# Will this change to a Trainium2 kernel pass its check?

The kernel runs 3 model parts in a row (mamba780, stable3, mt5d) on the 8 cores of one Trainium2 chip. It is written with Tile and Bass and kept as a source tree under src/, which a build step joins into one file. The check builds it, runs it in the instruction-level simulator with the race detector on, and compares the outputs with a reference. The source before the change passes.

## The change

~~~diff
--- a/src/mamba780/load.py
+++ b/src/mamba780/load.py
@@ -12,16 +12,18 @@
         (p.dt_bias, p.dt_bias[:], spread(get(ins, "dt_bias")[:])),
         (p.a_log, p.a_log[:], spread(get(ins, "a_log")[:])),
     ]
+def pair(p, ins):
+    return [(p.w_pair, p.w_pair[:], get(ins, "w_u").rearrange("(p k) c -> p k c", k=c.KT)[:, :, c.INNER:])]
 def late(p, ins, pid):
     return [
         (p.taps, p.taps[:, :c.OWN], get(ins, "taps")[:, bass.ds(pid * c.OWN, c.OWN)]),
         (p.skip, p.skip[:], spread(get(ins, "skip")[:])),
         (p.x_own, p.x_own[:], get(ins, "x")[:, bass.ds(pid * c.OUT, c.OUT)]),
     ]
+def gate(g, p, ins, at):
+    at.w_z = g.stream.load(p.w_z, p.w_z[:], ins["mamba780_w_z"].rearrange("(p k) c -> p k c", k=c.KT))
 def weights(g, p, ins, at, pid):
     u = ins["mamba780_w_u"].rearrange("(p k) c -> p k c", k=c.KT)
-    at.w_pair = g.stream.load(p.w_pair, p.w_pair[:], u[:, :, c.INNER:])
-    at.w_z = g.stream.load(p.w_z, p.w_z[:], ins["mamba780_w_z"].rearrange("(p k) c -> p k c", k=c.KT))
     at.w_val = g.stream.load(p.w_val, p.w_val[:], u[:, :, bass.ds(pid * c.OWN, c.OWN)])
     at.w_o = g.stream.load(p.w_o, p.w_o[:], ins["mamba780_w_o"].rearrange("(j p) c -> p j c", p=128))
 
--- a/src/mt5d/source.py
+++ b/src/mt5d/source.py
@@ -33,7 +33,7 @@
     def values(self):
         g, p = self.g, self.p
         nc, pe, act = g.nc, g.pe, g.act
-        ps = g.arena.bank(7)[:, :c.MT * c.OWN].rearrange("p (m c) -> p m c", m=c.MT)
+        ps = g.arena.bank(1)[:, :c.MT * c.OWN].rearrange("p (m c) -> p m c", m=c.MT)
         for m in range(c.MT):
             for kt in range(c.KT):
                 last = nc.tensor.matmul(ps[:, m, :], p.mt[:, kt, 128 * m:128 * m + 128], p.wcv[:, kt, :], start=kt == 0, stop=kt == c.KT - 1)
@@ -41,5 +41,5 @@
         nc.scalar.wait_ge(pe.sem, done)
         for i, cols in enumerate((slice(0, 64), slice(64, 96))):
             act.up(nc.scalar.copy(p.cv[:, :, i, cols], ps[:, :, cols]))
-        g.finished(p.mt, p.wcv, p.cv, g.arena.pairs[3])
+        g.finished(p.mt, p.wcv, p.cv, g.arena.pairs[0])
 
--- a/src/schedule.py
+++ b/src/schedule.py
@@ -23,9 +23,11 @@
     nc = g.nc
     with g.section("mamba in"):
         at.x = g.stream.vectors("m_x", nc.scalar, [(m.x, m.x[:], ins["mamba780_x"][:, :])])
+        at.w_pair = g.stream.vectors("m_pair", nc.scalar, m_load.pair(m, ins))
         at.early = g.stream.vectors("m_early", nc.scalar, m_load.early(m, ins))
         at.rows = g.stream.vectors("rows", nc.scalar, g.vectors.loads)
         at.pid = nc.sync.partition_id()
+        m_load.gate(g, m, ins, at)
         at.late = g.stream.vectors("m_late", nc.sync, m_load.late(m, ins, at.pid))
         m_load.weights(g, m, ins, at, at.pid)
         s_load.cache(g, s.k, ins["stable3_k_past"], range(1))
@@ -103,17 +105,18 @@
         softmax.powers(g, s, at, 2)
         softmax.weights(g, s, at, 2)
         nc.sync.wait_ge(g.pe.sem, at.scored)
-        g.stream.flight = 3
         t_load.rows(g, ins, "mem", t.mem)
+        for n in range(sc.THIRDS):
+            values.values(g, s, at, v_loads, n)
+        nc.sync.wait_ge(g.pe.sem, g.pe.n)
+        g.stream.flight = 4
         for names, tiles in ((("w_q", "w_k", "w_v"), (t.wq, t.wk, t.wv)), (("w_ck", "w_cv", "w_cq"), (t.wck, t.wcv, t.wcq))):
             t_load.heads(g, ins, at.pid, names, tiles)
+        t_load.out_weights(g, ins, "w_o", t.wo)
         s_load.rest_weights(g, s, ins, at.pid)
-        t_load.out_weights(g, ins, "w_o", t.wo)
         t_load.out_weights(g, ins, "w_co", t.wco)
         for name, tile in (("w_gate", t.wg), ("w_up", t.wu), ("w_down", t.wd)):
             t_load.rows(g, ins, name, tile)
-        for n in range(sc.THIRDS):
-            values.values(g, s, at, v_loads, n)
         values.new_weights(g, s, at)
         values.finish(g, s, at)
     x.gather(s.every[:, :32 * sc.B].rearrange("p (r h b) -> p r h b", r=8, h=sc.HEADS), s.mix[:], "R p h b -> S p R h b")
@@ -125,9 +128,9 @@
         span = slice(0, sc.HEAD_OUT)
         out.add(g, s.y_head, s.x_head, 2, span, out.multiply(g, s, s.wo_head, 2, span))
     x.gather(t.x[:], s.y_head[:], "R p c -> S p R c")
-    with g.section("rest out"):
-        for bank, span in ((4, slice(0, sc.MID_OUT)), (5, slice(sc.MID_OUT, sc.REST_OUT))):
-            out.add(g, s.y_rest, s.x_rest, bank, span, out.multiply(g, s, s.wo_rest, bank, span))
+    with g.section("source keys"):
+        src.keys(0)
+        src.keys(1)
     return src
 def decoder(g, s, t, at, x, ins, outs, src):
     nc = g.nc
@@ -136,14 +139,12 @@
         t_norm.norm(g, t, at, t.x, 0)
         own_attention.projections(g, t, at)
         own_attention.scores(g, t, at)
-        src.keys(0)
+        src.values()
         own_attention.mix(g, t, at)
-    x.gather(t.rests[:], s.y_rest[:], "R p c -> S p R c")
     x.gather(every1, t.mix[:], "R p t -> S p R t")
-    with g.section("source keys"):
-        src.keys(1)
-        src.values()
-        warm(g, 5, 2)
+    with g.section("clock a"):
+        warm(g, 7, 13)
+    mid, tail = slice(0, sc.MID_OUT), slice(sc.MID_OUT, sc.REST_OUT)
     with g.section("cross attention"):
         halves = add_out.add_out(g, t, at, t.every1, t.wo, t.x, t.x1)
         t_norm.norm(g, t, at, t.x1, 1, halves)
@@ -151,17 +152,21 @@
         t_norm.spread(g, t, at)
         t_norm.queries(g, t, at, q, 3)
         cross_attention.scores(g, t, at)
+        done = out.multiply(g, s, s.wo_rest, 2, mid)
         cross_attention.softmax(g, t, at)
         cross_attention.mix(g, t, at)
+        out.add(g, s.y_rest, s.x_rest, 2, mid, done)
     x.gather(every2, t.cmix[:], "R p t -> S p R t")
-    with g.section("clock b"):
-        warm(g, 7, 13)
-    with g.section("forward"):
+    with g.section("cross out"):
+        done = out.multiply(g, s, s.wo_rest, 7, tail)
         halves = add_out.add_out(g, t, at, t.every2, t.wco, t.x1, t.x2)
         for half in halves:
             nc.sync.wait_ge(*half)
         g.stream.vectors("t_own", nc.sync, [(t.x2_own, t.x2_own[:], t.x2[:, bass.ds(at.pid * 96, 96)])], t.x2)
-        t_norm.norm(g, t, at, t.x2, 2, halves)
+        out.add(g, s.y_rest, s.x_rest, 7, tail, done)
+    x.gather(t.rests[:], s.y_rest[:], "R p c -> S p R c")
+    with g.section("forward"):
+        t_norm.norm(g, t, at, t.x2, 2)
         switch(g, EXP_TANH)
         forward.hidden(g, t, at)
         t_norm.spread(g, t, at)
~~~

## Review

The diff moves source values from PSUM bank 7 to bank 1, before own attention's mix, and rests and stream loads are reordered. How does src/mt5d/source.py order its PSUM banks and its waits before the matmuls?

~~~text
$ cat -n src/mt5d/source.py | sed -n '1,50p'
1	from src.common.arena import BF16
2	from src.mt5d import config as c
3	class Source:
4	    def __init__(self, g, p):
5	        self.g, self.p, self.count, self.free = g, p, 0, {}
6	    def turn(self, engines):
7	        g, p = self.g, self.p
8	        nc, pe, act, dve = g.nc, g.pe, g.act, g.dve
9	        for letter in engines:
10	            kt, side = self.count, self.count % 2
11	            ps = g.arena.bank(6 + side, BF16)[:, :c.MEM]
12	            if side in self.free:
13	                nc.tensor.wait_ge(*self.free[side])
14	            for m in range(c.MT):
15	                last = nc.tensor.transpose(ps[:, 128 * m:128 * m + 128], p.mem[:, m, 128 * kt:128 * kt + 128], g.consts.ident[:])
16	            done = pe.up(last)
17	            count, engine, copy = (act, nc.scalar, nc.scalar.copy) if letter == "A" else (dve, nc.vector, nc.vector.tensor_copy)
18	            engine.wait_ge(pe.sem, done)
19	            self.free[side] = count.sem, count.up(copy(p.mt[:, kt, :], ps))
20	            self.count += 1
21	        g.finished(p.mem, p.mt, g.consts.ident, g.arena.pairs[3])
22	    def keys(self, half):
23	        g, p = self.g, self.p
24	        nc, pe, act = g.nc, g.pe, g.act
25	        ps = g.arena.bank(half)[:, :c.MEM // 2]
26	        cols = slice(c.MEM // 2 * half, c.MEM // 2 * (half + 1))
27	        for kt in range(c.KT):
28	            last = nc.tensor.matmul(ps, p.wck[:, kt, :], p.mt[:, kt, cols], start=kt == 0, stop=kt == c.KT - 1)
29	        done = pe.up(last)
30	        nc.scalar.wait_ge(pe.sem, done)
31	        act.up(nc.scalar.copy(p.ckt[:, cols], ps))
32	        g.finished(p.mt, p.wck, p.ckt, g.arena.pairs[0])
33	    def values(self):
34	        g, p = self.g, self.p
35	        nc, pe, act = g.nc, g.pe, g.act
36	        ps = g.arena.bank(7)[:, :c.MT * c.OWN].rearrange("p (m c) -> p m c", m=c.MT)
37	        for m in range(c.MT):
38	            for kt in range(c.KT):
39	                last = nc.tensor.matmul(ps[:, m, :], p.mt[:, kt, 128 * m:128 * m + 128], p.wcv[:, kt, :], start=kt == 0, stop=kt == c.KT - 1)
40	        done = pe.up(last)
41	        nc.scalar.wait_ge(pe.sem, done)
42	        for i, cols in enumerate((slice(0, 64), slice(64, 96))):
43	            act.up(nc.scalar.copy(p.cv[:, :, i, cols], ps[:, :, cols]))
44	        g.finished(p.mt, p.wcv, p.cv, g.arena.pairs[3])
~~~

Source.values starts its matmuls at line 39 with no wait of its own, and its only wait is the scalar engine's at line 41. The PSUM bank in line 36 comes from g.arena. How does the schedule order the stream loads around its first hunk?

~~~text
$ cat -n src/schedule.py | sed -n '1,80p'
1	from types import SimpleNamespace
2	from concourse import mybir
3	import concourse.bass as bass
4	from src.common import consts
5	from src.common.clock import warm
6	from src.common.tables import EXP_TANH, LOG_EXP, switch
7	from src.mamba780 import conv, decay, finish, gate, links, mix
8	from src.mamba780 import load as m_load
9	from src.mamba780 import norm as m_norm
10	from src.mt5d import add_out, cross_attention, forward, own_attention, prepare, source
11	from src.mt5d import load as t_load
12	from src.mt5d import norm as t_norm
13	from src.stable3 import config as sc
14	from src.stable3 import keys, masks, out, project, queries, scores, softmax, values
15	from src.stable3 import load as s_load
16	from src.stable3 import norm as s_norm
17	Engine = mybir.EngineType
18	ORDERED = {Engine.PE, Engine.Activation, Engine.DVE, Engine.Pool}
19	INT32 = mybir.dt.int32
20	def by_core(columns):
21	    return columns.rearrange("t (r c) -> t r c", r=8)
22	def mamba(g, m, s, t, at, x, ins, outs, turns):
23	    nc = g.nc
24	    with g.section("mamba in"):
25	        at.x = g.stream.vectors("m_x", nc.scalar, [(m.x, m.x[:], ins["mamba780_x"][:, :])])
26	        at.early = g.stream.vectors("m_early", nc.scalar, m_load.early(m, ins))
27	        at.rows = g.stream.vectors("rows", nc.scalar, g.vectors.loads)
28	        at.pid = nc.sync.partition_id()
29	        at.late = g.stream.vectors("m_late", nc.sync, m_load.late(m, ins, at.pid))
30	        m_load.weights(g, m, ins, at, at.pid)
31	        s_load.cache(g, s.k, ins["stable3_k_past"], range(1))
32	        g.stream.vectors("s_vectors", nc.sync, s_load.vectors(s, ins))
33	        s_load.cache(g, s.k, ins["stable3_k_past"], range(1, 12))
34	        switch(g, LOG_EXP)
35	        at.ready = consts.build(g)
36	        at.cleared = links.clear(g, m)
37	        queries.clear(g, s)
38	        masks.masks(g, s, at)
39	        conv.diagonals(g, m, at, range(3, 5), at.early, 7)
40	        m_norm.norm(g, m, at)
41	        decay.steps(g, m, at)
42	        switch(g, EXP_TANH)
43	        conv.diagonals(g, m, at, range(0, 3), at.late, 6)
44	        at.pair = conv.conv(g, m, at, m.w_pair, at.w_pair, (3, 2), (4, 5))
45	        decay.fade(g, m, at)
46	        at.vectors = g.vectors.turn(g, at.rows, 7)
47	        gate.gate(g, m, at)
48	        links.links(g, m, at)
49	        conv.skips(g, m, at)
50	        at.val = conv.conv(g, m, at, m.w_val, at.w_val, (0, 3), (6, 7))
51	        links.weighted(g, m, at)
52	        mix.mix(g, m, at)
53	        mix.parts(g, m, at)
54	        switch(g, LOG_EXP)
55	    x.deal(m.every[:].bitcast(INT32), m.mine[:].bitcast(INT32), "R p S c -> S p R c")
56	    with g.section("turn a"):
57	        turns.turn("ADADADADADADAD")
58	    with g.section("mamba out"):
59	        finish.finish(g, m, at)
60	    x.gather(m.y0[:], m.y[:], "R p c -> S p R c")
61	    nc.gpsimd.dma_start(out=by_core(outs[0][:, :]), in_=m.y0[:])
62	    with g.section("turn b"):
63	        turns.turn("ADADADA")
64	def stable(g, m, s, t, at, x, ins, outs, turns):
65	    nc = g.nc
66	    with g.section("attention"):
67	        own = s_load.residual(g, s, m.y0, nc.gpsimd.partition_id())
68	        s_norm.stats(g, s, at, m.y0)
69	        nc.sync.wait_ge(g.dve.sem, at.arrived)
70	        weights = s_load.projections(g, s, ins)
71	        turns.turn("DA")
72	        s_norm.norm(g, s, at, m.y0)
73	        turns.turn("ADA")
74	        project.project(g, s, at, range(0, 1), weights)
75	        turns.turn("DA")
76	        project.project(g, s, at, range(1, 2), weights)
77	        turns.turn("DA")
78	        project.project(g, s, at, range(2, 5), weights)
79	        v_loads = s_load.cache(g, s.v, ins["stable3_v_past"], range(8))
80	        nc.sync.wait_ge(*own)
~~~

The hunks past line 80 move source.keys, source.values, the rest output and the gather into t.rests. What stands before and after each moved statement in the remaining lines?

~~~text
$ cat -n src/schedule.py | sed -n '81,160p'
81	        nc.sync.wait_ge(g.pe.sem, at.h_read)
82	        v_loads += s_load.cache(g, s.v, ins["stable3_v_past"], range(8, 11))
83	        s_load.head_weights(g, s, ins, at.pid)
84	        v_loads += s_load.cache(g, s.v, ins["stable3_v_past"], range(11, 12))
85	        values.clear(g, s, at)
86	        project.turn(g, s, at, 0)
87	        queries.queries(g, s, at)
88	        scores.scores(g, s, at, turns, 0)
89	        scored = [at.scored]
90	        project.turn(g, s, at, 1)
91	        project.product(g, s, at)
92	        softmax.new_scores(g, s, at)
93	        scores.rows(g, s, at, 0, scored[0])
94	        scores.scores(g, s, at, turns, 1)
95	        scored.append(at.scored)
96	        scores.scores(g, s, at, turns, 2)
97	        softmax.powers(g, s, at, 0)
98	        scores.rows(g, s, at, 1, scored[1])
99	        softmax.weights(g, s, at, 0)
100	        softmax.powers(g, s, at, 1)
101	        scores.rows(g, s, at, 2, at.scored)
102	        softmax.weights(g, s, at, 1)
103	        softmax.powers(g, s, at, 2)
104	        softmax.weights(g, s, at, 2)
105	        nc.sync.wait_ge(g.pe.sem, at.scored)
106	        g.stream.flight = 3
107	        t_load.rows(g, ins, "mem", t.mem)
108	        for names, tiles in ((("w_q", "w_k", "w_v"), (t.wq, t.wk, t.wv)), (("w_ck", "w_cv", "w_cq"), (t.wck, t.wcv, t.wcq))):
109	            t_load.heads(g, ins, at.pid, names, tiles)
110	        s_load.rest_weights(g, s, ins, at.pid)
111	        t_load.out_weights(g, ins, "w_o", t.wo)
112	        t_load.out_weights(g, ins, "w_co", t.wco)
113	        for name, tile in (("w_gate", t.wg), ("w_up", t.wu), ("w_down", t.wd)):
114	            t_load.rows(g, ins, name, tile)
115	        for n in range(sc.THIRDS):
116	            values.values(g, s, at, v_loads, n)
117	        values.new_weights(g, s, at)
118	        values.finish(g, s, at)
119	    x.gather(s.every[:, :32 * sc.B].rearrange("p (r h b) -> p r h b", r=8, h=sc.HEADS), s.mix[:], "R p h b -> S p R h b")
120	    src = source.Source(g, t)
121	    with g.section("source"):
122	        prepare.prepare(g, t)
123	        src.turn("ADADAD")
124	    with g.section("head out"):
125	        span = slice(0, sc.HEAD_OUT)
126	        out.add(g, s.y_head, s.x_head, 2, span, out.multiply(g, s, s.wo_head, 2, span))
127	    x.gather(t.x[:], s.y_head[:], "R p c -> S p R c")
128	    with g.section("rest out"):
129	        for bank, span in ((4, slice(0, sc.MID_OUT)), (5, slice(sc.MID_OUT, sc.REST_OUT))):
130	            out.add(g, s.y_rest, s.x_rest, bank, span, out.multiply(g, s, s.wo_rest, bank, span))
131	    return src
132	def decoder(g, s, t, at, x, ins, outs, src):
133	    nc = g.nc
134	    every1, every2 = (e[:].rearrange("p (r t) -> p r t", r=8) for e in (t.every1, t.every2))
135	    with g.section("own attention"):
136	        t_norm.norm(g, t, at, t.x, 0)
137	        own_attention.projections(g, t, at)
138	        own_attention.scores(g, t, at)
139	        src.keys(0)
140	        own_attention.mix(g, t, at)
141	    x.gather(t.rests[:], s.y_rest[:], "R p c -> S p R c")
142	    x.gather(every1, t.mix[:], "R p t -> S p R t")
143	    with g.section("source keys"):
144	        src.keys(1)
145	        src.values()
146	        warm(g, 5, 2)
147	    with g.section("cross attention"):
148	        halves = add_out.add_out(g, t, at, t.every1, t.wo, t.x, t.x1)
149	        t_norm.norm(g, t, at, t.x1, 1, halves)
150	        q = t_norm.project(g, t, at, t.wcq, 3)
151	        t_norm.spread(g, t, at)
152	        t_norm.queries(g, t, at, q, 3)
153	        cross_attention.scores(g, t, at)
154	        cross_attention.softmax(g, t, at)
155	        cross_attention.mix(g, t, at)
156	    x.gather(every2, t.cmix[:], "R p t -> S p R t")
157	    with g.section("clock b"):
158	        warm(g, 7, 13)
159	    with g.section("forward"):
160	        halves = add_out.add_out(g, t, at, t.every2, t.wco, t.x1, t.x2)
~~~

The schedule lines put source.values, after the change, between own_attention.scores and own_attention.mix, and lines 33-44 hold no wait before its matmuls. Both rest products also leave the place before t_norm.norm. Which banks do scores and mix in own_attention use, and which waits guard them?

~~~text
$ cat -n src/mt5d/own_attention.py | sed -n '1,75p'
1	from concourse import mybir
2	from src.common.arena import BF16
3	from src.mt5d import config as c
4	from src.mt5d.norm import project, queries, spread
5	Act, Alu, Axis = mybir.ActivationFunctionType, mybir.AluOpType, mybir.AxisListType
6	def projections(g, p, at):
7	    nc, k, pe, act, dve = g.nc, g.consts, g.pe, g.act, g.dve
8	    q = project(g, p, at, p.wq, 3)
9	    keys = project(g, p, at, p.wk, 4)
10	    ps = g.arena.bank(5)[:c.T, :c.OWN]
11	    for kt in range(c.KT):
12	        last = nc.tensor.matmul(ps, p.xt[:, kt, :], p.wv[:, kt, :], start=kt == 0, stop=kt == c.KT - 1)
13	    v = pe.up(last)
14	    spread(g, p, at)
15	    queries(g, p, at, q, 3)
16	    nc.vector.wait_ge(pe.sem, keys)
17	    at.kt = dve.up(nc.vector.tensor_tensor(p.kt[:], g.arena.bank(4)[:, :c.T], p.rb[:], Alu.mult))
18	    nc.scalar.wait_ge(pe.sem, v)
19	    nc.scalar.wait_ge(act.sem, at.rstd)
20	    for i, cols in enumerate((slice(0, 64), slice(64, 96))):
21	        at.v = act.up(nc.scalar.activation(p.v[:, i, cols], ps[:, cols], Act.Copy, scale=p.rstd[:]))
22	    g.finished(p.wq, p.wk, p.wv, p.xt, p.qt, p.kt, p.v, p.rb, p.rstd, *g.arena.pairs[1:3])
23	def scores(g, p, at):
24	    nc, k, pe, act, dve = g.nc, g.consts, g.pe, g.act, g.dve
25	    ps = g.arena.bank(6)[:c.T, :2 * c.T].rearrange("p (i r) -> p i r", i=2)
26	    nc.tensor.matmul(ps, k.ident[:c.T, :c.T], p.hide[:], start=True, stop=False, skip_group_check=True)
27	    nc.tensor.wait_ge(dve.sem, at.kt)
28	    for i in range(2):
29	        last = nc.tensor.matmul(ps[:, i, :], p.qt[:, i, :], p.kt[:], start=False, stop=i == 1, skip_group_check=True)
30	    scored = pe.up(last)
31	    nc.vector.wait_ge(pe.sem, scored)
32	    top = dve.up(nc.vector.tensor_reduce(p.top[:], ps, Axis.X, Alu.max))
33	    nc.vector.wait_ge(dve.sem, top)
34	    bias = dve.up(nc.vector.tensor_scalar(p.bias[:], p.top[:], -c.SCALE, None, Alu.mult))
35	    nc.scalar.wait_ge(dve.sem, bias)
36	    for i in range(2):
37	        at.e = act.up(nc.scalar.activation(p.e[:, i, :], ps[:, i, :], Act.Exp, bias=p.bias[:, i:i + 1], scale=c.SCALE, accum_out=p.total[:, i:i + 1]))
38	    g.finished(p.hide, p.qt, p.kt, p.top, p.bias, p.e, p.total, k.ident, g.arena.pairs[3])
39	def mix(g, p, at):
40	    nc, k, pe, act, dve = g.nc, g.consts, g.pe, g.act, g.dve
41	    nc.vector.wait_ge(act.sem, at.e)
42	    inverse = dve.up(nc.vector.reciprocal(p.inverse[:], p.total[:]))
43	    nc.vector.wait_ge(dve.sem, inverse)
44	    pt = g.arena.bank(7, BF16)[:c.T, :2 * c.T]
45	    for i in range(2):
46	        scaled = dve.up(nc.vector.tensor_scalar(p.p[:, i, :], p.e[:, i, :], p.inverse[:, i:i + 1], None, Alu.mult))
47	        nc.tensor.wait_ge(dve.sem, scaled)
48	        last = nc.tensor.transpose(pt[:, c.T * i:c.T * i + c.T], p.p[:, i, :], k.ident[:c.T, :c.T])
49	    turned = pe.up(last)
50	    nc.vector.wait_ge(pe.sem, turned)
51	    copied = dve.up(nc.vector.tensor_copy(p.pt[:], pt))
52	    nc.tensor.wait_ge(dve.sem, copied)
53	    nc.tensor.wait_ge(act.sem, at.v)
54	    mix = g.arena.bank(3)[:c.OWN, :c.T]
55	    for i in range(2):
56	        last = nc.tensor.matmul(mix, p.v[:, i, :], p.pt[:, c.T * i:c.T * i + c.T], start=i == 0, stop=i == 1)
57	    mixed = pe.up(last)
58	    nc.vector.wait_ge(pe.sem, mixed)
59	    dve.up(nc.vector.tensor_copy(p.mix[:], mix))
60	    g.finished(p.e, p.total, p.inverse, p.p, p.pt, p.v, p.mix, k.ident, g.arena.pairs[1], g.arena.pairs[3])
~~~

Source.values takes g.arena.bank and g.arena.pairs from the diff. How does the arena in src/common/arena.py map banks to pairs?

~~~text
$ cat -n src/common/arena.py | sed -n '1,70p'
1	from concourse import mybir
2	from src.common import memory
3	BF16, F32 = mybir.dt.bfloat16, mybir.dt.float32
4	BYTES = {BF16: 2, F32: 4}
5	class Region:
6	    def __init__(self, arena, start, end):
7	        self.arena, self.start, self.end, self.at = arena, start, end, start
8	    def again(self, skip=0):
9	        return Region(self.arena, self.start + skip, self.end)
10	    def take(self, name, shape, dtype, owner=None):
11	        count = BYTES[dtype]
12	        for n in shape[1:]:
13	            count *= n
14	        at = (self.at + 31) // 32 * 32
15	        assert at + count <= self.end, f"{name}: {at + count - self.end} bytes too many"
16	        self.at = at + count
17	        tensor = self.arena.nc.alloc_sbuf_tensor_at(name, list(shape), dtype, offset=self.arena.base + at)
18	        if owner is not None:
19	            owner.append(tensor)
20	        return tensor
21	class Arena:
22	    def __init__(self, nc, stack):
23	        self.nc = nc
24	        slab = stack.enter_context(nc.sbuf_tensor("arena", [128, memory.SIZE], mybir.dt.uint8))
25	        self.base = nc.lookup_mloc(slab).addr
26	        for name, (start, end) in memory.SPANS.items():
27	            setattr(self, name, Region(self, start, end))
28	        self.pairs = [nc.alloc_psum_tensor(f"pair{i}", [128, 1024], F32) for i in range(4)]
29	    def bank(self, i, dtype=F32):
30	        span = self.pairs[i // 2][:, 512 * (i % 2):512 * (i % 2) + 512]
31	        return span if dtype is F32 else span.bitcast(dtype)
~~~

The changed schedule calls t_norm.norm, spread, project and queries around the moved work and drops halves from the last norm call. Which banks and waits does src/mt5d/norm.py use?

~~~text
$ cat -n src/mt5d/norm.py | sed -n '1,80p'
1	from concourse import mybir
2	from src.common.arena import BF16
3	from src.mt5d import config as c
4	Act, Alu = mybir.ActivationFunctionType, mybir.AluOpType
5	def norm(g, p, at, x, which, halves=()):
6	    nc, k, pe, act, dve = g.nc, g.consts, g.pe, g.act, g.dve
7	    flat = x[:] if len(x.shape) == 2 else x[:].rearrange("p r c -> p (r c)")
8	    for ready in halves:
9	        nc.scalar.wait_ge(*ready)
10	    squares = act.up(nc.scalar.activation(p.junk[:], flat, Act.Square, accum_out=p.ssq[:]))
11	    nc.scalar.wait_ge(act.sem, squares)
12	    log = act.up(nc.scalar.activation(p.log[:], p.ssq[:], Act.Ln, scale=1.0 / c.D, bias=k.eps6[:c.T]))
13	    nc.scalar.wait_ge(act.sem, log)
14	    rstd = at.rstd = act.up(nc.scalar.activation(p.rstd[:], p.log[:], Act.Exp, scale=-0.5))
15	    for half in range(2):
16	        ps = g.arena.bank(half, BF16)[:, :3 * c.T]
17	        if halves:
18	            nc.tensor.wait_ge(*halves[half])
19	        for i in range(3):
20	            kt = 3 * half + i
21	            last = nc.tensor.transpose(ps[:, c.T * i:c.T * i + c.T], flat[:, 128 * kt:128 * kt + 128], k.ident[:c.T, :c.T])
22	        done = pe.up(last)
23	        nc.vector.wait_ge(pe.sem, done)
24	        gain = p.gains[which][:, 3 * half:3 * half + 3].unsqueeze(2).to_broadcast([128, 3, c.T])
25	        at.xt = dve.up(nc.vector.tensor_tensor(p.xt[:, 3 * half:3 * half + 3, :], ps.rearrange("p (k t) -> p k t", k=3), gain, Alu.mult))
26	    nc.vector.wait_ge(act.sem, rstd)
27	    diag = dve.up(nc.vector.tensor_scalar(p.rdiag[:], k.ident32[:c.T, :c.T], p.rstd[:], None, Alu.mult))
28	    at.diag = diag
29	    g.finished(x, p.junk, p.ssq, p.log, p.rstd, p.xt, g.vectors.columns, p.rdiag, k.ident, k.ident32, k.eps6, g.arena.pairs[0])
30	def spread(g, p, at):
31	    nc, k, pe, dve = g.nc, g.consts, g.pe, g.dve
32	    ps = g.arena.bank(2)[:, :c.T]
33	    nc.tensor.wait_ge(dve.sem, at.diag)
34	    done = pe.up(nc.tensor.matmul(ps, k.ones32[:c.T, :], p.rdiag[:], start=True, stop=True))
35	    nc.vector.wait_ge(pe.sem, done)
36	    at.rb = dve.up(nc.vector.tensor_copy(p.rb[:], ps))
37	    g.finished(p.rdiag, p.rb, k.ones32, g.arena.pairs[1])
38	def project(g, p, at, weights, bank, ready=()):
39	    nc, pe, dve = g.nc, g.pe, g.dve
40	    for ticket in ready:
41	        nc.tensor.wait_ge(*ticket)
42	    nc.tensor.wait_ge(dve.sem, at.xt)
43	    ps = g.arena.bank(bank)[:, :c.T]
44	    for kt in range(c.KT):
45	        last = nc.tensor.matmul(ps, weights[:, kt, :], p.xt[:, kt, :], start=kt == 0, stop=kt == c.KT - 1)
46	    done = pe.up(last)
47	    g.finished(weights, p.xt, g.arena.pairs[bank // 2])
48	    return done
49	def queries(g, p, at, done, bank):
50	    nc, pe, dve = g.nc, g.pe, g.dve
51	    ps = g.arena.bank(bank)[:, :c.T]
52	    nc.vector.wait_ge(pe.sem, done)
53	    nc.vector.wait_ge(dve.sem, at.rb)
54	    for i in range(2):
55	        half = slice(64 * i, 64 * i + 64)
56	        at.qt = dve.up(nc.vector.tensor_tensor(p.qt[half, i, :], ps[half], p.rb[half], Alu.mult))
57	    g.finished(p.qt, p.rb, g.arena.pairs[bank // 2])
~~~

At own_attention.py:10-60 the banks are 2, 3, 4, 5, 6 and 7, and norm.py:16 uses banks 0 and 1, whose vector reader the tensor engine awaits at line 42. Banks are halves of pairs (arena.py:30). The diff puts a rest product in bank 2 between scores and softmax: which banks does cross attention use?

~~~text
$ cat -n src/mt5d/cross_attention.py | sed -n '1,75p'
1	from concourse import mybir
2	from src.common.arena import BF16
3	from src.mt5d import config as c
4	Act, Alu, Axis = mybir.ActivationFunctionType, mybir.AluOpType, mybir.AxisListType
5	CUTS = (slice(0, 512), slice(512, 640))
6	def scores(g, p, at):
7	    nc, pe, dve = g.nc, g.pe, g.dve
8	    nc.tensor.wait_ge(dve.sem, at.qt)
9	    at.scored = []
10	    for i in range(2):
11	        for j, cols in enumerate(CUTS):
12	            last = nc.tensor.matmul(g.arena.bank(4 + 2 * i + j)[:c.T, :cols.stop - cols.start], p.qt[:, i, :], p.ckt[:, cols], start=True, stop=True)
13	        at.scored.append(pe.up(last))
14	    g.finished(p.qt, p.ckt, *g.arena.pairs[2:])
15	def softmax(g, p, at):
16	    nc, pe, act, dve = g.nc, g.pe, g.act, g.dve
17	    at.cp = []
18	    for i in range(2):
19	        one, two = slice(i, i + 1), slice(2 * i, 2 * i + 2)
20	        nc.vector.wait_ge(pe.sem, at.scored[i])
21	        for j, cols in enumerate(CUTS):
22	            tops = dve.up(nc.vector.tensor_reduce(p.tops[:, 2 * i + j:2 * i + j + 1], g.arena.bank(4 + 2 * i + j)[:c.T, :cols.stop - cols.start], Axis.X, Alu.max))
23	        nc.vector.wait_ge(dve.sem, tops)
24	        bias = dve.up(nc.vector.tensor_scalar(p.bias[:, one], p.tops[:, 2 * i:2 * i + 1], p.tops[:, 2 * i + 1:2 * i + 2], -c.SCALE, Alu.max, Alu.mult))
25	        nc.scalar.wait_ge(dve.sem, bias)
26	        for j, cols in enumerate(CUTS):
27	            e = act.up(nc.scalar.activation(p.ce[:, i, cols], g.arena.bank(4 + 2 * i + j)[:c.T, :cols.stop - cols.start], Act.Exp,
28	                                            bias=p.bias[:, one], scale=c.SCALE, accum_out=p.totals[:, 2 * i + j:2 * i + j + 1]))
29	        at.cp.append(e)
30	    for i in range(2):
31	        one = slice(i, i + 1)
32	        nc.vector.wait_ge(act.sem, at.cp[i])
33	        total = dve.up(nc.vector.tensor_tensor(p.total[:, one], p.totals[:, 2 * i:2 * i + 1], p.totals[:, 2 * i + 1:2 * i + 2], Alu.add))
34	        nc.vector.wait_ge(dve.sem, total)
35	        inverse = dve.up(nc.vector.reciprocal(p.inverse[:, one], p.total[:, one]))
36	        nc.vector.wait_ge(dve.sem, inverse)
37	        at.cp[i] = dve.up(nc.vector.tensor_scalar(p.cp[:, i, :], p.ce[:, i, :], p.inverse[:, one], None, Alu.mult))
38	    g.finished(p.tops, p.bias, p.ce, p.cp, p.total, p.totals, p.inverse, *g.arena.pairs[2:])
39	def mix(g, p, at):
40	    nc, k, pe, act, dve = g.nc, g.consts, g.pe, g.act, g.dve
41	    copied = []
42	    for i in range(2):
43	        pt = g.arena.bank(i, BF16)[:, :c.MT * c.T]
44	        nc.tensor.wait_ge(dve.sem, at.cp[i])
45	        for m in range(c.MT):
46	            last = nc.tensor.transpose(pt[:, c.T * m:c.T * m + c.T], p.cp[:, i, 128 * m:128 * m + 128], k.ident[:c.T, :c.T])
47	        turned = pe.up(last)
48	        count, engine, copy = (dve, nc.vector, nc.vector.tensor_copy) if i else (act, nc.scalar, nc.scalar.copy)
49	        engine.wait_ge(pe.sem, turned)
50	        copied.append((count.sem, count.up(copy(p.cpt[:, i, :], pt))))
51	    out = g.arena.bank(3)[:c.OWN, :c.T]
52	    for i in range(2):
53	        nc.tensor.wait_ge(*copied[i])
54	        for m in range(c.MT):
55	            last = nc.tensor.matmul(out, p.cv[:, m, i, :], p.cpt[:, i, c.T * m:c.T * m + c.T], start=(i, m) == (0, 0), stop=(i, m) == (1, c.MT - 1))
56	    mixed = pe.up(last)
57	    nc.vector.wait_ge(pe.sem, mixed)
58	    dve.up(nc.vector.tensor_copy(p.cmix[:], out))
59	    g.finished(p.cp, p.cpt, p.cv, p.cmix, k.ident, *g.arena.pairs[:2])
~~~

The diff splits out.multiply from out.add, with other work between them. What do these two functions in src/stable3/out.py await, and which tiles do they read or write?

~~~text
$ cat -n src/stable3/out.py | sed -n '1,50p'
1	from concourse import mybir
2	from src.stable3 import config as c
3	Alu = mybir.AluOpType
4	def multiply(g, p, weights, bank, cols):
5	    ps = g.arena.bank(bank)[:, :cols.stop - cols.start]
6	    for i in range(32):
7	        last = g.nc.tensor.matmul(ps, p.every[:, c.B * i:c.B * i + 128], weights[:, i, cols], start=i == 0, stop=i == 31)
8	    done = g.pe.up(last)
9	    g.finished(p.every, weights, g.arena.pairs[bank // 2])
10	    return done
11	def add(g, y, x, bank, cols, done):
12	    g.nc.vector.wait_ge(g.pe.sem, done)
13	    g.dve.up(g.nc.vector.tensor_tensor(y[:, cols], g.arena.bank(bank)[:c.B, :cols.stop - cols.start], x[:, cols], Alu.add))
14	    g.finished(y, x, g.arena.pairs[bank // 2])
~~~

The arena regions come from memory.SPANS (arena.py:26), and the diff lengthens the life of wo_rest, x_rest and s.every while y_rest, w_pair, cv and the loads move. Where are these tiles taken, and which bounds do the regions have?

~~~text
$ grep -rnE 'again\(|SPANS|^SIZE|take\(.*(every|rest|w_pair|w_z|cv|ckt|wo|wco|rests|cmix|wq|mem|wg|wu|wd|mt|k_|v_|x2)|"[a-z_0-9]+": \(' src
src/main.py:17:        "mamba780_dt_bias": (CORES,), "mamba780_a_log": (CORES,), "mamba780_skip": (CORES,), "mamba780_g_o": (CORES,),
src/main.py:19:        "stable3_k_past": (None, CORES, None, None), "stable3_v_past": (None, CORES, None, None),
src/stable3/plan.py:8:        keys, values, first, second, third = (x.again() for x in (r.keys, r.values, r.first, r.second, r.third))
src/stable3/plan.py:12:        take(first, "wo_head", [c.HEAD, 32, c.HEAD_OUT], BF16)
src/stable3/plan.py:13:        take(first, "wo_rest", [c.HEAD, 32, c.REST_OUT], BF16)
src/stable3/plan.py:14:        take(r.values.again(49920), "h", [128, c.D], BF16)
src/stable3/plan.py:15:        take(second, "every", [c.HEAD, 32 * c.B + 32], BF16)
src/stable3/plan.py:31:            take(r.rest, name, shape, dtype)
src/stable3/plan.py:32:        work = r.third.again()
src/stable3/plan.py:40:            take(work, name, shape, dtype)
src/mamba780/plan.py:6:        work = r.values.again()
src/mamba780/plan.py:10:        first, second = r.first.again(), r.second.again()
src/mamba780/plan.py:11:        take(first, "w_pair", [128, c.KT, 256], BF16)
src/mamba780/plan.py:13:        take(first, "w_z", [128, c.KT, c.OWN], BF16)
src/mamba780/plan.py:32:            take(work, name, shape, dtype)
src/mamba780/plan.py:33:        inbox = r.values.again(55040)
src/mamba780/plan.py:34:        take(inbox, "every", [128, 8, c.PART], BF16)
src/common/arena.py:8:    def again(self, skip=0):
src/common/arena.py:26:        for name, (start, end) in memory.SPANS.items():
src/common/memory.py:1:SIZE = 211968
src/common/memory.py:2:SPANS = {
src/common/memory.py:3:    "keys": (0, 61440),
src/common/memory.py:4:    "values": (61440, 122976),
src/common/memory.py:5:    "first": (122976, 147552),
src/common/memory.py:6:    "second": (147552, 156864),
src/common/memory.py:7:    "third": (156864, 195264),
src/common/memory.py:8:    "rest": (195264, 211968),
src/mt5d/plan.py:10:        keys, values = r.keys.again(), r.values.again()
~~~

Cross attention takes banks 4 to 7 for scores, 0, 1 and 3 for mix; its PE wait at.qt follows the read of bank 2 by spread, so bank 2 at multiply is ordered. SPANS and the start of mt5d/plan.py:10 are printed. Which mt5d tiles lie over the spans keys and values?

~~~text
$ cat -n src/mt5d/plan.py | sed -n '1,70p'
1	from src.common.arena import BF16, F32
2	from src.mt5d import config as c
3	class Plan:
4	    def __init__(self, r, spare, gaps):
5	        def take(region, name, shape, dtype):
6	            setattr(self, name, region.take("t_" + name, shape, dtype))
7	        for region, names in zip(gaps, (("wq", "wk"), ("wv", "wck", "wcv"), ("wcq",))):
8	            for name in names:
9	                take(region, name, [128, c.KT, c.OWN if name.endswith("v") else c.QK], BF16)
10	        keys, values = r.keys.again(), r.values.again()
11	        for name, shape in (
12	            ("mem", [128, c.MT, c.D]), ("wo", [c.OWN, 8, c.D]), ("wco", [c.OWN, 8, c.D]),
13	            ("wg", [128, c.KT, c.HID]), ("wu", [128, c.KT, c.HID]), ("wd", [128, c.HT, c.D]),
14	            ("x", [c.T, 8, c.OWN]), ("every1", [c.OWN, 8 * c.T]), ("every2", [c.OWN, 8 * c.T]),
15	            ("every3", [c.T, 8, c.OWN]), ("last", [c.T, 8, c.OWN]), ("rests", [c.T, 8, 224]),
16	        ):
17	            take(keys, name, shape, BF16)
18	        for name, shape in (
19	            ("qt", [128, 2, c.T]),
20	            ("v", [c.T, 2, c.OWN]),
21	            ("cv", [128, c.MT, 2, c.OWN]),
22	            ("hide", [c.T, 2, c.T]),
23	        ):
24	            take(spare, name, shape, BF16)
25	        for name, shape, dtype in (
26	            ("junk", [c.T, c.D], BF16), ("ssq", [c.T, 1], F32), ("log", [c.T, 1], F32), ("rstd", [c.T, 1], F32), ("rdiag", [c.T, c.T], F32),
27	            ("rb", [128, c.T], F32), ("xt", [128, c.KT, c.T], BF16), ("kt", [128, c.T], BF16),
28	            ("top", [c.T, 2], F32), ("tops", [c.T, 4], F32), ("bias", [c.T, 2], F32), ("total", [c.T, 2], F32), ("totals", [c.T, 4], F32), ("inverse", [c.T, 2], F32),
29	            ("e", [c.T, 2, c.T], BF16), ("p", [c.T, 2, c.T], BF16), ("pt", [c.T, 2 * c.T], BF16), ("mix", [c.OWN, c.T], BF16),
30	            ("mt", [128, c.KT, c.MEM], BF16), ("ckt", [128, c.MEM], BF16), ("ce", [c.T, 2, c.MEM], BF16), ("cp", [c.T, 2, c.MEM], BF16),
31	            ("cpt", [128, 2, c.MT * c.T], BF16), ("cmix", [c.OWN, c.T], BF16),
32	            ("x1", [c.T, c.D], BF16), ("x2", [c.T, c.D], BF16), ("x2_own", [c.T, c.OWN], BF16),
33	            ("gate", [128, c.HT, c.T], F32), ("act", [128, c.HT, c.T], F32), ("up", [128, c.HT, c.T], F32), ("hid", [128, c.HT, c.T], BF16),
34	            ("parts", [c.T, 8, c.OWN], BF16), ("y", [c.T, c.OWN], BF16),
35	        ):
36	            take(values, name, shape, dtype)
~~~

The diff changes g.stream.flight, g.stream.load and g.stream.vectors and puts a wait on g.pe.n. How are flight, load and vectors defined in src/common/stream.py?

~~~text
$ grep -rnE 'flight|def |sem|class |tile_critical|queue|wait_ge|dma_start' src/common/stream.py
2:class Stream:
3:    def __init__(self, tc):
5:        self.ring = [tc.alloc_semaphore(f"load{i}") for i in range(DEPTH)]
7:        self.flight = DEPTH
8:    def enter(self, done):
10:    def load(self, tensor, out, source):
12:        sem = self.ring[slot]
14:            self.nc.sync.wait_ge(sem, self.counts[slot])
15:        before = (self.issued - self.flight) % DEPTH
16:        if self.flight < DEPTH and self.counts[before]:
17:            self.nc.sync.wait_ge(self.ring[before], self.counts[before])
18:        self.nc.sync.dma_start(out=out, in_=source).then_inc(sem, 16)
21:        self.done[(sem, self.counts[slot])] = [tensor[:]]
22:        return sem, self.counts[slot]
23:    def vectors(self, name, engine, loads, *sources):
24:        sem, count = self.tc.alloc_semaphore(name), 16 * len(loads)
26:            engine.dma_start(out=out, in_=source).then_inc(sem, 16)
27:        self.done[(sem, count)] = [t[:] for t in {id(t): t for t in [*sources, *(t for t, _, _ in loads)]}.values()]
28:        return sem, count
~~~

Stream.py:13-17 waits for the slot before it issues, and t.rests lies in keys and t.mt in values; the grep did not show finished or section. wo_rest, every, y_rest and x_rest now live into cross attention. Where do the tiles of src/stable3/plan.py and the passed spare and gaps lie?

~~~text
$ cat -n src/stable3/plan.py | sed -n '1,45p'
1	from src.common.arena import BF16, F32
2	from src.stable3 import config as c
3	class Plan:
4	    def __init__(self, r):
5	        def take(region, name, shape, dtype):
6	            tensor = region.take("s_" + name, shape, dtype)
7	            setattr(self, name, tensor)
8	        keys, values, first, second, third = (x.again() for x in (r.keys, r.values, r.first, r.second, r.third))
9	        self.k = [keys.take(f"s_k{i}", [128, c.IN_TILE * c.ROW], BF16) for i in range(c.PAIRS // c.IN_TILE)]
10	        self.v = [values.take(f"s_v{i}", [128, c.IN_TILE * c.ROW], BF16) for i in range(c.PAIRS // c.IN_TILE)]
11	        self.w = [third.take(f"s_w{i}", [128, 3, c.GROUP, c.OWN], BF16) for i in range(c.KT // c.GROUP)]
12	        take(first, "wo_head", [c.HEAD, 32, c.HEAD_OUT], BF16)
13	        take(first, "wo_rest", [c.HEAD, 32, c.REST_OUT], BF16)
14	        take(r.values.again(49920), "h", [128, c.D], BF16)
15	        take(second, "every", [c.HEAD, 32 * c.B + 32], BF16)
16	        for name, shape, dtype in (
17	            ("gb", [128, 2, c.KT], BF16), ("gain", [128, 2, c.KT], F32), ("turn", [c.B, 2, 2 * c.ROT], BF16),
18	            ("sums", [128, 3], F32), ("weights", [128, 3], F32), ("mean", [128, 1], F32), ("sq", [128, 2], F32), ("var", [128, 1], F32),
19	            ("log", [128, 1], F32), ("rstd", [128, 1], F32),
20	            ("ht", [128, c.KT, c.B], BF16), ("q", [c.B, c.HEADS, 2 * c.PAD + c.HEAD], BF16), ("k_new", [c.B, c.HEADS, c.HEAD], BF16), ("straight", [c.B, 2, c.HEADS, 2 * c.ROT], F32), ("swap", [c.B, 2, c.HEADS, 2, c.ROT], F32),
21	            ("v_new", [c.B, c.OWN], BF16), ("s_new", [c.B, c.HEADS], F32),
22	            ("new", [128, c.THIRDS], F32), ("top", [128, c.THIRDS], F32), ("shift_by", [128, c.THIRDS], F32), ("total", [128, c.THIRDS], F32),
23	            ("p_new", [128, c.THIRDS], F32), ("inverse", [128, c.THIRDS], F32),
24	            ("by_seq", [c.B, 2, 16], F32),
25	            ("third", [c.B, c.THIRDS], F32),
26	            ("by_pair", [128, 16, 2], F32),
27	            ("by_head", [128, 2, 2], F32),
28	            ("by_side", [128, 2], F32),
29	            ("x_head", [c.B, c.HEAD_OUT], BF16), ("x_rest", [c.B, c.REST_OUT], BF16),
30	        ):
31	            take(r.rest, name, shape, dtype)
32	        work = r.third.again()
33	        for name, shape, dtype in (
34	            ("product", [c.B, c.HEADS, c.HEAD], F32), ("s_spread", [c.B, 2, 2, 16, 2], F32), ("qb", [128, 12, c.HEADS, c.B], BF16),
35	            ("mask", [128, c.LOW, 2, 16], F32), ("st", [128, c.THIRDS, c.SPAN], F32), ("e", [128, c.THIRDS, c.SPAN], BF16), ("p", [128, c.THIRDS, c.SPAN], BF16),
36	            ("pb", [128, c.THIRDS, c.LOW, c.IN_THIRD, 2 * c.HEADS], BF16), ("p_spread", [128, c.THIRDS, 32], F32),
37	            ("new_diag", [c.B, c.HEADS, c.B], BF16), ("mix", [c.HEAD, c.HEADS, c.B], BF16),
38	            ("y_head", [c.B, c.HEAD_OUT], BF16), ("y_rest", [c.B, c.REST_OUT], BF16),
39	        ):
40	            take(work, name, shape, dtype)
41	        self.spare = work
42	        self.gaps = [second, first, r.rest]
~~~

stable3/plan.py:41-42 shows that spare and gaps continue behind y_rest, every and wo_rest, so the mt5d tiles taken from them share no bytes with these. Still open: the bank of the add_out product beside bank 7, the order kept by section, finished and gather, and the start of w_pair. Do these open places hold in the check of the changed kernel?

## Verdict

1. Source.values moves to bank 1 and before own_attention.mix. Before, it used bank 7 in a later section. Bank 7 would now clash with the transposes at own_attention.py:44-48; mix and scores use banks 3, 6 and 7 instead. 2. Bank 1 in this section is read by the vector engine at norm.py:25; project waits for at.xt (norm.py:42) on the tensor engine ahead of values, so the overwrite is ordered. The bank is half of pairs[0] (arena.py:30), which the change names in finished. 3. The mid product takes bank 2. Its earlier reader gives at.rb (norm.py:36); queries waits for it, and cross_attention.py:8 waits for at.qt. Cross attention uses banks 4 to 7, 0, 1 and 3. The later uses of every, wo_rest and y_rest are safe from the tiles in spare and gaps, which are taken behind them (stable3/plan.py:41-42). The mt5d tiles otherwise lie in keys and values. 5. The sync queue waits for g.pe.n after the v loads are issued (schedule.py:79-84), so likely no cycle; later weights then load after the reads by values. Stream.load waits for its slot (stream.py:14). 6. Open: the banks of add_out beside bank 7 in cross out, and the code of section, finished and gather; these likely order the moved gather and the norm without halves. The risk that weighs most is bank 1, and it comes out ordered.

Forecast: passes.

## The check

~~~text
tile_stack_mamba780_stable3_mt5d.py: 43 modules, 1539 lines
Relative error of output 0 in the simulator: 3.768e-03
Relative error of output 1 in the simulator: 4.822e-03
Relative error of output 2 in the simulator: 7.800e-03
1 passed
~~~

## What the pass rests on

The check printed 1 passed, which says the open places held in that run but does not show why. This patch puts source.values back on bank 7 at its new place. Does anything else order the scalar engine's copies to t.cv against the transposes that own_attention.mix writes to bank 7?

The choice of bank 1 keeps the product of Source.values away from bank 7, where own_attention.mix puts its transposes (own_attention.py:44-48). On bank 7 the scalar engine copies the product to t.cv after at.e, while the tensor engine awaits only scaled, and scaled follows at.e alone through own_attention.py:41. No line that was read makes the transposes wait for the copies, so the tensor engine should overwrite bytes of bank 7 that the scalar engine still reads.

~~~diff
--- a/src/mt5d/source.py
+++ b/src/mt5d/source.py
@@ -33,7 +33,7 @@
     def values(self):
         g, p = self.g, self.p
         nc, pe, act = g.nc, g.pe, g.act
-        ps = g.arena.bank(1)[:, :c.MT * c.OWN].rearrange("p (m c) -> p m c", m=c.MT)
+        ps = g.arena.bank(7)[:, :c.MT * c.OWN].rearrange("p (m c) -> p m c", m=c.MT)
         for m in range(c.MT):
             for kt in range(c.KT):
                 last = nc.tensor.matmul(ps[:, m, :], p.mt[:, kt, 128 * m:128 * m + 128], p.wcv[:, kt, :], start=kt == 0, stop=kt == c.KT - 1)
@@ -41,5 +41,5 @@
         nc.scalar.wait_ge(pe.sem, done)
         for i, cols in enumerate((slice(0, 64), slice(64, 96))):
             act.up(nc.scalar.copy(p.cv[:, :, i, cols], ps[:, :, cols]))
-        g.finished(p.mt, p.wcv, p.cv, g.arena.pairs[0])
+        g.finished(p.mt, p.wcv, p.cv, g.arena.pairs[3])
 
~~~

A data race: the race detector should report a RaceCondition on pair3 between the tensor engine's transpose at own_attention.py:48 and the scalar engine's copy at source.py:43.

~~~text
tile_stack_mamba780_stable3_mt5d.py: 43 modules, 1539 lines
E   concourse.bass_interp.WorkerRaceCondition: Worker process crashed during simulation: 1 (exit code 1), 2 (exit code 1), 3 (exit code 1), 4 (exit code 1), 5 (exit code 1), 6 (exit code 1), 7 (exit code 1), 8 (exit code 1)
E   Worker 1 raised bass_rust.PsumBankConflict: PSUM bank conflict (core 0): Activation READ(pair3) and the earlier PE WRITE(pair3) both use PSUM bank 7, partitions 0-31, and nothing orders them: the earlier instruction is PE instruction #1316 and engine Activation is only synchronized with PE instructions through #1315. Two engines may not access one 2048-byte PSUM bank within the same 32-partition quadrant at the same time, reads included and whether or not their bytes overlap (here partitions 0-95 on PE and 0-127 on Activation): the bank is one single-ported RAM per partition and the hardware does not arbitrate. On trn2 the NEFF runs to completion and NRT reports TRAINIUM_NC_ERROR_TYPE_PSUM_COLLISION (NRT_EXEC_COMPLETED_WITH_ERR, code 1004), a colliding read can return corrupted data and a colliding Activation or DVE write is mostly dropped; measured for every pairing of a PE write, an Activation read or write and a DVE read or write in one block, clean across quadrants and across banks. Order the two with a semaphore wait, or put them on different banks. (neuron-cc's scheduler fe
E   Prior Instruction I-2547 :  PE Matmult wait:S[dve]>=160 out=[dt.bfloat16@pair3_set+1024:[[2048, 96], [1, 96]]] in=[dt.bfloat16@timed_kernel/ident_94_set:[[128, 96], [1, 96]], dt.bfloat16@timed_kernel/t_p_256_set:[[192, 96], [1, 96]]] start_tensor_calc=True stop_tensor_calc=True is_transpose=True tile_size=(128, 128) tile_position=(0, 0)  layer=timed_kernel
E   Current Instruction I-2540 : ACT TensorCopy wait:S[pe]>=91 out=[dt.bfloat16@timed_kernel/t_cv_239_set:[[960, 128], [192, 5], [1, 64]]] in=[dt.float32@pair3_set+512:[[1024, 128], [96, 5], [1, 64]]]  update:S[act]++1 layer=timed_kernel
E   Prior WRITE AP: PhysicalAccessPattern(ap=[[2048, 96], [1, 96]], offset=1024, dtype=dt.bfloat16, dynamic_ap_info=None, memref='pair3', memsetref='pair3_set', shape_register=None, bass_ap=None)
E   Current READ AP: PhysicalAccessPattern(ap=[[1024, 128], [96, 5], [1, 64]], offset=512, dtype=dt.float32, dynamic_ap_info=None, memref='pair3', memsetref='pair3_set', shape_register=None, bass_ap=None)
E   Prior Instruction Traceback:
E     File "test_sim_stack_mamba780_stable3_mt5d.py", line 1161, in test_tile_stack_mamba780_stable3_mt5d
E       _rtest()
E     File "test_sim_stack_mamba780_stable3_mt5d.py", line 867, in test_tile_stack_mamba780_stable3_mt5d
E       _ret = tile_stack_mamba780_stable3_mt5d_kernel(tc, ins, outs)
E     File "src/main.py:33, in tile_stack_mamba780_stable3_mt5d_kernel
E       schedule__run(g, m, s, t, common_exchange__Exchange(cc), ins, outs)
E     File "src/schedule.py:190, in schedule__run
E       schedule__decoder(g, s, t, at, x, ins, outs, src)
E     File "src/schedule.py:143, in schedule__decoder
E       mt5d_own_attention__mix(g, t, at)
E     File "src/mt5d/own_attention.py:48, in mt5d_own_attention__mix
E       last = nc.tensor.transpose(pt[:, mt5d_config__T * i:mt5d_config__T * i + mt5d_config__T], p.p[:, i, :], k.ident[:mt5d_config__T, :mt5d_config__T])
E   Current Instruction Traceback:
E     File "test_sim_stack_mamba780_stable3_mt5d.py", line 1161, in test_tile_stack_mamba780_stable3_mt5d
E       _rtest()
E     File "test_sim_stack_mamba780_stable3_mt5d.py", line 867, in test_tile_stack_mamba780_stable3_mt5d
E       _ret = tile_stack_mamba780_stable3_mt5d_kernel(tc, ins, outs)
E     File "src/main.py:33, in tile_stack_mamba780_stable3_mt5d_kernel
E       schedule__run(g, m, s, t, common_exchange__Exchange(cc), ins, outs)
E     File "src/schedule.py:190, in schedule__run
E       schedule__decoder(g, s, t, at, x, ins, outs, src)
E     File "src/schedule.py:142, in schedule__decoder
E       src.values()
E     File "src/mt5d/source.py:43, in values
E       act.up(nc.scalar.copy(p.cv[:, :, i, cols], ps[:, :, cols]))
E   (The other workers' errors are in this exception's `raised`, and on stderr.)
1 failed
~~~

## Why

The change to `src/schedule.py` puts `Source.values` before `own_attention.mix`, and `src/mt5d/source.py` gives its product bank 1, while `mix` transposes into bank 7. The changed kernel passed. With values back on bank 7 at the new place, the check raised `PsumBankConflict` on pair3: nothing ordered the tensor engine's transpose at `own_attention.py:48` and the scalar engine's copy at `source.py:43`. So the second run bears out the choice of bank. No run isolates the other moves, nor the wait for `at.xt` (`norm.py:42`) that stands before values on bank 1.

In these runs, values placed just before `mix` failed on the bank of its transposes and held on bank 1; before the change, values on bank 7 held in a later section.

Read before the verdict: src/mt5d/source.py:1-50, src/schedule.py:1-80, src/schedule.py:81-160, src/mt5d/own_attention.py:1-75, src/common/arena.py:1-70, src/mt5d/norm.py:1-80, src/mt5d/cross_attention.py:1-75, src/stable3/out.py:1-50, src/mt5d/plan.py:1-70, src/stable3/plan.py:1-45.
